# Will this change to a Trainium2 kernel pass its check?

The kernel runs 3 model parts in a row (beit, qwen317, starcoder3) on the 8 cores of one Trainium2 chip. It is written with Tile and Bass and kept as a source tree under src/, which a build step joins into one file. The check builds it, runs it in the instruction-level simulator with the race detector on, and compares the outputs with a reference. The source before the change passes.

## The change

~~~diff
--- a/src/order/qwen.py
+++ b/src/order/qwen.py
@@ -84,7 +84,7 @@
     at = b_mlp.down(k, at._replace(w=beit_down), 2, 4, turned2, 30)
     nc.sync.wait_ge(*attention_done)
     up = [load for i, gate in enumerate((None, None, (s.pw, 2 * at.w))) for load in star.loads(k, i, gate)]
-    stream.issue(k, up, pauses={4: (s.pw, 2 * w + 6), 8: (s.pw, 2 * w + 11)})
+    stream.issue(k, up, pauses={4: (s.pw, 2 * w + 11)})
     norm.table(k)
     step[0] = at
     q_mlp.block(k, w + 2, w, 0, 1, 0, 13, normed)
@@ -97,7 +97,7 @@
     q_mlp.block(k, w, w, 1, 0, 0, 14, normed, {8: rstd(1, 35)})
     q_mlp.block(k, w, w, 1, 0, 1, 14, normed)
     nc.sync.wait_ge(s.pw, 2 * w + 2)
-    stream.issue(k, [load for i in range(3, 6) for load in star.loads(k, i, None)], pauses={2: (s.sent[16], 16)})
+    stream.issue(k, [load for i in (3, 4) for load in star.loads(k, i, None)], pauses={2: (s.sent[16], 16)})
     def arrive():
         norm.table(k)
         n = step[0].n
--- a/src/order/star.py
+++ b/src/order/star.py
@@ -55,15 +55,16 @@
         for x in (15, 16):
             eng.wait_ge(s.sent[x], 16)
     b_mlp.send(k, 12, REST, [beit_down])
-    stream.issue(k, star.loads(k, 6, (s.pw, 2 * step[0].w + 1)))
+    stream.issue(k, star.loads(k, 5, (s.pw, 2 * step[0].w + 1)))
+    stream.issue(k, star.loads(k, 6, None))
     down(0, 0, 21, between=rest(0, made))
+    b_mlp.send(k, 12, REST, [beit_down])
     y1 = all_rows(t.qy[:], t.qrows[:32, :2048], y1_done[0], (by_act, by_dve))
     nc.scalar.wait_ge(*y1[0])
     nc.scalar.copy(t.qrows[:32, 2048:], t.qrows[:32, :1024]).then_inc(s.res2, 1)
     for gate in y1:
         nc.gpsimd.wait_ge(*gate)
     first.send(k, [((), 20, first.rows_of(k.y[1]), t.qrows[:32, :2048])])
-    down(0, 1, 22)
     made = step[0].w
     step[0] = step[0]._replace(w=made + 1)
     s_mlp.block(k, made, 1, 0, 18)
@@ -72,14 +73,15 @@
     s_mlp.block(k, made, 1, 1, 18, {12: turn(1, made)})
     s_mlp.activate(k, made, 1, 1)
     y0 = all_rows(t.by[:], t.brows[:], (s.nd, step[0].dve), (by_dve,))
-    down(0, 2, 23)
+    down(0, 1, 22)
     nc.tensor.wait_ge(*y1[1])
     nc.tensor.wait_ge(s.res2, 1)
     landed(k, nc.tensor, "sbias")
     leave(0, 0, 21)
+    first.send(k, [(y0, 19, first.rows_of(k.y[0]), t.brows[:]), *s_tok.piece(k, 0, gates[0])])
+    down(0, 2, 23)
+    down(1, 0, 24, between=rest(1, made))
     leave(0, 1, 22)
-    first.send(k, [(y0, 19, first.rows_of(k.y[0]), t.brows[:]), *s_tok.piece(k, 0, gates[1])])
-    down(1, 0, 24, between=rest(1, made))
     down(1, 1, 25)
     leave(0, 2, 23)
     first.send(k, s_tok.piece(k, 1, gates[2]))
--- a/src/starcoder3/plan.py
+++ b/src/starcoder3/plan.py
@@ -17,9 +17,9 @@
     *stack(Q + 61_440, 6, 7, ("shidt", [128, 2, 768], BF)),
     *stack(A + 42_752, 7, 7, ("srows", [80, 6, 512], BF)),
     *stack(Q + 73_728, 7, 7, ("sgot", [128, 2, 3072], BF)),
-    *stack(arena.BEIT_W, 7, 7, *((f"sout{i}", [128, 2, n, 512], BF) for i, n in enumerate((2, 1, 1, 1, 1)))),
+    *stack(arena.BEIT_W, 7, 7, *((f"sout{i}", [128, 2, n, 512], BF) for i, n in enumerate((1, 2, 1, 1, 1)))),
 ]
-PIECES = ((0, 2, 27), (2, 3, 28), (3, 4, 29), (4, 5, 32), (5, 6, 33))
+PIECES = ((0, 1, 27), (1, 3, 28), (3, 4, 29), (4, 5, 32), (5, 6, 33))
 UNDER_OUT = ("qact", "qhr", "qhidt", "qn", "qsw", "qv", "qkt", "qp", "bqkv_w", "bo_w", "bup_w", "bdown_w", "sup1_w")
 def loads(k, part, gate):
     up, t = k.ins["starcoder3_w_up"], k.t
~~~

## Review

No result has been printed yet. The change moves loads, sends, down and leave calls in src/order/star.py and resizes the sout pieces in src/starcoder3/plan.py. What order of calls and gates does src/order/star.py hold before the change?

~~~text
$ cat -n src/order/star.py | sed -n '1,80p'
1	from src.beit import mlp as b_mlp
2	from src.beit.config import REST
3	from src.common import first, norm, stream
4	from src.common.evac import by_act, by_dve
5	from src.common.rows import rows
6	from src.common.stream import landed
7	from src.qwen317 import tokens as q_tok
8	from src.starcoder3 import mlp as s_mlp, plan as star, tokens as s_tok
9	def mlp(k, at, beit_down):
10	    nc, s, t = k.nc, k.s, k.t
11	    step, turned = [at], []
12	    def turn(m, made):
13	        def stage():
14	            turned.append(step[0].n)
15	            step[0] = s_mlp.turn(k, step[0], m, made, 0)
16	        return stage
17	    def rest(m, made):
18	        def stage():
19	            n = step[0].n
20	            step[0] = s_mlp.turn(k, step[0], m, made, 1)
21	            nc.tensor.wait_ge(s.fn[n % 4], n // 4 + 1)
22	        return stage
23	    def enter():
24	        n = step[0].n
25	        y1_done.append((s.fn[n % 4], n // 4 + 1))
26	        step[0] = s_tok.arrive_sum(k, q_tok.leave(k, step[0], 1, 16), 1, n)
27	    def center():
28	        step[0] = s_tok.arrive_center(k, step[0], 1)
29	    def finish():
30	        step[0] = s_tok.arrive_finish(k, step[0], 1, 18)
31	        b_mlp.table(k)
32	        s_mlp.activate(k, step[0].w, 0, 0)
33	    def up0():
34	        w = step[0].w
35	        s_mlp.block(k, w, 0, 0, 17, {16: enter, 22: center})
36	        s_mlp.block(k, w, 0, 1, 17, {5: finish})
37	        s_mlp.activate(k, w, 0, 1)
38	        turn(0, w)()
39	        step[0] = step[0]._replace(w=w + 1)
40	        return w
41	    def down(m, i, *xs, **more):
42	        w = step[0].w
43	        s_mlp.down(k, step[0], m, i, turned[m], xs, **more)
44	        step[0] = step[0]._replace(w=w + 1)
45	    def leave(m, i, x, last=None):
46	        step[0], there = s_tok.leave(k, step[0], m, i, (x, last or x))
47	        gates.append(there)
48	    def all_rows(y, out, ready, copies):
49	        n = step[0].n
50	        step[0] = rows(k, step[0], y, out, ready, copies)
51	        return [(s.fn[q % 4], q // 4 + 1) for q in range(n, step[0].n)]
52	    y1_done, gates = [], []
53	    made = up0()
54	    for eng in (nc.scalar, nc.vector):
55	        for x in (15, 16):
56	            eng.wait_ge(s.sent[x], 16)
57	    b_mlp.send(k, 12, REST, [beit_down])
58	    stream.issue(k, star.loads(k, 6, (s.pw, 2 * step[0].w + 1)))
59	    down(0, 0, 21, between=rest(0, made))
60	    y1 = all_rows(t.qy[:], t.qrows[:32, :2048], y1_done[0], (by_act, by_dve))
61	    nc.scalar.wait_ge(*y1[0])
62	    nc.scalar.copy(t.qrows[:32, 2048:], t.qrows[:32, :1024]).then_inc(s.res2, 1)
63	    for gate in y1:
64	        nc.gpsimd.wait_ge(*gate)
65	    first.send(k, [((), 20, first.rows_of(k.y[1]), t.qrows[:32, :2048])])
66	    down(0, 1, 22)
67	    made = step[0].w
68	    step[0] = step[0]._replace(w=made + 1)
69	    s_mlp.block(k, made, 1, 0, 18)
70	    s_mlp.activate(k, made, 1, 0)
71	    step[0] = b_mlp.leave(k, step[0], (12,), REST, 0)
72	    s_mlp.block(k, made, 1, 1, 18, {12: turn(1, made)})
73	    s_mlp.activate(k, made, 1, 1)
74	    y0 = all_rows(t.by[:], t.brows[:], (s.nd, step[0].dve), (by_dve,))
75	    down(0, 2, 23)
76	    nc.tensor.wait_ge(*y1[1])
77	    nc.tensor.wait_ge(s.res2, 1)
78	    landed(k, nc.tensor, "sbias")
79	    leave(0, 0, 21)
80	    leave(0, 1, 22)
~~~

Line 57 of src/order/star.py calls b_mlp.send for exchange 12, and the change would issue that call twice: it keeps this one and adds a second one after down(0, 0, 21). What does send in src/beit/mlp.py write, and what does leave wait for?

~~~text
$ cat -n src/beit/mlp.py | sed -n '1,80p'
1	from src.beit import residual
2	from src.beit.config import EPS, WIDTH
3	from src.beit.plan import tiles_of, vec
4	from src.common import exchange, norm, project
5	from src.common.arena import narrow
6	from src.common.evac import by_dve
7	from src.common.matmul import accumulate, fold
8	from src.common.stream import landed
9	from src.common.types import AF
10	def table(k):
11	    k.nc.scalar.preload_act_table_set("gelu_apprx_tanh_and_others")
12	def own(k, tiles):
13	    return slice(16 * tiles[0], 16 * tiles[-1] + 16)
14	def enter_sum(k, at, x_in, tiles, place):
15	    nc, t, n, o = k.nc, k.t, at.n, own(k, tiles)
16	    for x in x_in:
17	        nc.tensor.wait_ge(k.s.got[x], 16)
18	    sums = fold(k, n, [tiles_of(k, "bgot", (m,))[:, 0, :] for m in tiles], 8)
19	    at = residual.add(k, at._replace(n=n + 1), n, sums, "ls_a", o.start, o.stop, t.bxt[:, o, :], place)
20	    return norm.ln_sum(k, at, t.bxt[:, o, :], place)
21	def enter_center(k, at, tiles, place, step=None):
22	    return norm.ln_center(k, at, k.t.bxt[:, own(k, tiles), :], WIDTH, place, step)
23	def enter_finish(k, at, tiles, place, step=None):
24	    o = own(k, tiles)
25	    at = norm.ln_finish(k, at, vec(k, "g_m"), vec(k, "b_m"), WIDTH, EPS, k.t.bhs[:, o, :], place, step)
26	    return residual.add_bias(k, at, o.start, o.stop), at.dve
27	def gather(k, x, tiles, step):
28	    k.nc.gpsimd.wait_ge(k.s.nd, step)
29	    exchange.gather(k, x, tiles_of(k, "bhall", tiles).rearrange("p (m r t) c -> p m r (t c)", r=8, t=16),
30	                    k.t.bhs[:, own(k, tiles), :].rearrange("p (m t) c -> p m (t c)", t=16))
31	def up(k, at, m, x):
32	    nc, s, t, n = k.nc, k.s, k.t, at.n
33	    nc.tensor.wait_ge(s.got[x], 16)
34	    landed(k, nc.tensor, "bup_w")
35	    nc.tensor.wait_ge(s.fn[n % 4], n // 4)
36	    accumulate(k, narrow(k, n), lambda j: tiles_of(k, "bhall", (m,))[:, :, j], lambda j: t.bup_w[:, j, :], 8, t.brow[:]).then_inc(s.pn, 1)
37	    return at._replace(n=n + 1)
38	def activate(k, i, n, after=None):
39	    nc, s = k.nc, k.s
40	    if after is not None:
41	        nc.scalar.wait_ge(s.pn, after + 1)
42	    nc.scalar.wait_ge(s.pn, n + 1)
43	    nc.scalar.activation(k.t.bhr[:, i % 2, :], narrow(k, n), AF.Gelu_apprx_tanh).then_inc(s.fn[n % 4], 1)
44	def turn(k, at, i, made, copy=by_dve):
45	    project.turn(k, at.n, k.t.bhr[:, i % 2, :], range(4), k.t.bhidt[:, i % 2, :], (k.s.fn[made % 4], made // 4 + 1), copy)
46	    return at._replace(n=at.n + 1)
47	def down(k, at, m, i, turned, sent, halves=(0, 1)):
48	    t = k.t
49	    if 0 in halves:
50	        landed(k, k.nc.tensor, "bdown_w")
51	        k.nc.tensor.wait_ge(k.s.fn[turned % 4], turned // 4 + 1)
52	    project.down(k, at.w, lambda c: t.bhidt[:, i % 2, c * 128:c * 128 + 128], lambda c, cols: t.bdown_w[:, c, cols], 4,
53	                 tiles_of(k, "bpart", (m,))[:, 0, :], ((k.s.sent[sent], 16),), halves)
54	    return at._replace(w=at.w + (1 in halves))
55	def send(k, x, tiles, ends):
56	    for w in ends:
57	        k.nc.gpsimd.wait_ge(k.s.fw[w % 2], 2 * (w // 2) + 2)
58	    exchange.scatter(k, x, tiles_of(k, "bgot" if tiles[0] >= 3 else "blate", tiles), tiles_of(k, "bpart", tiles))
59	def leave(k, at, x_in, tiles, place):
60	    t, n, o = k.t, at.n, own(k, tiles)
61	    for x in x_in:
62	        k.nc.tensor.wait_ge(k.s.got[x], 16)
63	    got = tiles_of(k, "bgot" if tiles[0] >= 3 else "blate", tiles)
64	    sums = fold(k, n, [got[:, i, :] for i in range(len(tiles))], 8)
65	    return residual.add(k, at._replace(n=n + 1), n, sums, "ls_m", o.start, o.stop, t.by[:, o, :], place)
~~~

send at lines 55-58 of src/beit/mlp.py waits on s.fw and calls exchange.scatter, and leave waits for s.got[x] at 16. The doubled call repeats scatter on 12. Which semaphores does exchange.scatter raise?

~~~text
$ cat -n src/common/exchange.py | sed -n '1,80p'
1	def scatter(k, x, out, in_):
2	    return k.nc.gpsimd.remote_dma_broadcast_einops(
3	        out, in_, remote_sem=k.s.got[x], local_sem=k.s.sent[x], rearrange="R (S p) m f -> S (R p) m f", sizes={"p": 16})
4	def gather(k, x, out, in_):
5	    return k.nc.gpsimd.remote_dma_broadcast_einops(
6	        out, in_, remote_sem=k.s.got[x], local_sem=k.s.sent[x], repeat="R p m f -> S p m R f")
7	def grant(k, c):
8	    return k.nc.gpsimd.remote_sem_update_broadcast(remote_sem=k.s.credit[c], local_sem=k.s.credit_sent[c])
~~~

The change turns PIECES into widths 1, 2, 1, 1, 1 with the same exchange numbers 27, 28, 29, 32, 33. What do src/starcoder3/plan.py lines say of loads, of the sout sizes and of which weights lie where?

~~~text
$ cat -n src/starcoder3/plan.py | sed -n '1,70p'
1	from src.common import arena
2	from src.common.arena import stack
3	from src.common.stream import by_features, by_rows
4	from src.common.types import BF
5	A, Q = arena.ACTS, arena.QWEN_W
6	ROWS = [
7	    *stack(14_848, 0, 9, ("srow", [1, 768], BF)),
8	    *stack(17_664, 0, 9, ("pick", [33, 32], BF)),
9	    *stack(Q, 4, 7, ("sup0_w", [128, 16, 768], BF)),
10	    *stack(arena.BEIT_W + 12_288, 5, 7, ("sup1_w", [128, 8, 768], BF)),
11	    *stack(Q + 24_576, 6, 7, *((f"sdown{i}_w", [128, 6, 1024], BF) for i in range(3))),
12	    *stack(A + 10_240, 5, 6, ("shall0", [128, 128, 24], BF)),
13	    *stack(Q + 89_088, 6, 7, ("shall1", [128, 128, 24], BF)),
14	    *stack(A + 37_376, 5, 7, ("shs", [128, 32, 24], BF)),
15	    *stack(Q + 86_016, 6, 7, ("shr", [128, 2, 768], BF)),
16	    *stack(A, 7, 7, ("spart", [128, 2, 3072], BF)),
17	    *stack(Q + 61_440, 6, 7, ("shidt", [128, 2, 768], BF)),
18	    *stack(A + 42_752, 7, 7, ("srows", [80, 6, 512], BF)),
19	    *stack(Q + 73_728, 7, 7, ("sgot", [128, 2, 3072], BF)),
20	    *stack(arena.BEIT_W, 7, 7, *((f"sout{i}", [128, 2, n, 512], BF) for i, n in enumerate((2, 1, 1, 1, 1)))),
21	]
22	PIECES = ((0, 2, 27), (2, 3, 28), (3, 4, 29), (4, 5, 32), (5, 6, 33))
23	UNDER_OUT = ("qact", "qhr", "qhidt", "qn", "qsw", "qv", "qkt", "qp", "bqkv_w", "bo_w", "bup_w", "bdown_w", "sup1_w")
24	def loads(k, part, gate):
25	    up, t = k.ins["starcoder3_w_up"], k.t
26	    if part < 2:
27	        chunks = [d for h in range(2) for d in by_features(t.sup0_w[:, 8 * h:8 * h + 8, :], up, h, 2)]
28	        yield f"sup{part}", (chunks[:5], chunks[5:])[part], gate
29	    elif part == 2:
30	        yield "sup2", by_features(t.sup1_w, up, 2, 2), gate
31	        yield "sbias", [(t.qrows[32:33, :], k.ins["starcoder3_b_down"][:].unsqueeze(0))], None
32	    else:
33	        i = max(0, part - 4)
34	        rows = by_rows(getattr(t, f"sdown{i}_w"), k.ins["starcoder3_w_down"], i, 0)
35	        yield f"sdown{i}" if part > 3 else "sdown", (rows[:3], rows[3:], rows, rows)[part - 3], gate
36	def up_weight(k, j, cols):
37	    return k.t.sup0_w[:, j, cols] if j < 16 else k.t.sup1_w[:, j - 16, cols]
~~~

The change issues s_tok.piece(k, 0) with gates[0] in place of gates[1], and before leave(0, 1, 22). How does src/starcoder3/tokens.py fill the sout tiles, index PIECES and form the gate that leave returns?

~~~text
$ cat -n src/starcoder3/tokens.py | sed -n '1,80p'
1	from src.common import exchange, first, norm
2	from src.common.arena import wide
3	from src.common.evac import by_act, by_dve
4	from src.qwen317.plan import vec
5	from src.qwen317.tokens import spread
6	from src.starcoder3.config import EPS, TWICE, WIDTH
7	from src.starcoder3.plan import PIECES
8	def own(k, m):
9	    return k.t.qy[:, 16 * m:16 * m + 16, :]
10	def arrive_sum(k, at, m, n):
11	    k.nc.vector.wait_ge(k.s.fn[n % 4], n // 4 + 1)
12	    return norm.ln_sum(k, at, own(k, m), twice=TWICE)
13	def arrive_center(k, at, m):
14	    return norm.ln_center(k, at, own(k, m), WIDTH, twice=TWICE)
15	def arrive_finish(k, at, m, x):
16	    nc, s, t = k.nc, k.s, k.t
17	    out = t.shs[:, 16 * m:16 * m + 16, :]
18	    at = norm.ln_finish(k, at, vec(k, "starcoder3_g_m"), vec(k, "starcoder3_b_m"), WIDTH, EPS, out, twice=TWICE)
19	    nc.gpsimd.wait_ge(s.nd, at.dve)
20	    exchange.gather(k, x, spread((t.shall0, t.shall1)[m][:]), out.rearrange("p (m t) c -> p m (t c)", t=16))
21	    return at
22	def leave(k, at, m, i, xs):
23	    nc, s, t, w = k.nc, k.s, k.t, at.w
24	    nc.tensor.wait_ge(s.fw[w % 2], 2 * (w // 2))
25	    bank = lambda h: wide(k, w)[64 * h:64 * h + 16, 512 * h:512 * h + 512]
26	    cols = lambda h: slice(1024 * i + 512 * h, 1024 * i + 512 * h + 512)
27	    for h in range(2):
28	        nc.tensor.matmul(bank(h), t.pick[:, 16 * m:16 * m + 16], t.qrows[:, cols(h)], start=True, stop=False)
29	    for h in range(2):
30	        nc.tensor.wait_ge(s.got[xs[h]], 16)
31	        nc.tensor.matmul(bank(h), t.sel[:], t.sgot[:, m, cols(h)], start=False, stop=True).then_inc(s.pw, 1)
32	        if h:
33	            nc.scalar.wait_ge(s.fw[w % 2], 2 * (w // 2) + 1)
34	        (by_act if h else by_dve)(k, t.srows[64 * h:64 * h + 16, 3 * m + i, :], bank(h), (s.pw, 2 * w + 1 + h), s.fw[w % 2])
35	    return at._replace(w=w + 1), [(s.fw[w % 2], 2 * (w // 2) + 1 + h) for h in range(2)]
36	def piece(k, i, gates):
37	    a, b, x = PIECES[i]
38	    flat = lambda v: v.rearrange("p i f -> p (i f)")
39	    return [([gates[h]], x, first.tokens_of(flat(getattr(k.t, f"sout{i}")[:, h])), flat(k.t.srows[64 * h:64 * h + 16, a:b, :])) for h in range(2)]
~~~

The change also moves the load of part 5 from src/order/qwen.py to src/order/star.py and alters the pauses of a stream.issue. What does src/common/stream.py do with loads, gates and pauses, and on which queue?

~~~text
$ cat -n src/common/stream.py | sed -n '1,80p'
1	from src.common.sems import LOADS
2	def issue(k, loads, depth=LOADS, pauses={}):
3	    nc, ring, base = k.nc, k.s.ld, k.dmas
4	    for name, dmas, gate in loads:
5	        if gate is not None:
6	            nc.sync.wait_ge(*gate)
7	        for dst, src in dmas:
8	            i = k.dmas
9	            if i - base in pauses:
10	                nc.sync.wait_ge(*pauses[i - base])
11	            if i >= depth:
12	                nc.sync.wait_ge(ring[(i - depth) % LOADS], 16 * ((i - depth) // LOADS + 1))
13	            nc.sync.dma_start(dst, src).then_inc(ring[i % LOADS], 16)
14	            k.dmas = i + 1
15	        k.load[name] = (k.dmas - min(len(dmas), LOADS), k.dmas)
16	def landed(k, eng, *names):
17	    for name in names:
18	        for i in range(*k.load[name]):
19	            eng.wait_ge(k.s.ld[i % LOADS], 16 * (i // LOADS + 1))
20	def by_features(dst, w, h, n=1):
21	    rows = w.rearrange("(h p j) n -> h p j n", p=128, j=8)
22	    return [(dst[:, j:j + n, :], rows[h, :, j:j + n, :]) for j in range(0, 8, n)]
23	def by_rows(dst, w, block, to=None):
24	    part = lambda b: slice(1024 * b, 1024 * b + 1024)
25	    rows = w.rearrange("(c p) n -> c p n", p=128)
26	    return [(dst[:, c, part(block if to is None else to)], rows[c, :, part(block)]) for c in range(rows.shape[0])]
~~~

The first hunk of the change touches src/order/qwen.py near lines 84 to 90, where the pause before DMA 4 goes from 2 * w + 6 to 2 * w + 11 and the one at 8 goes away. What work and loads stand around these lines?

~~~text
$ cat -n src/order/qwen.py | sed -n '50,125p'
50	    at = q_tok.enter(k, at, 0, 10, 13, 34)
51	    n = at.n
52	    at = q_attn.turn(k, at, 1)
53	    at = q_attn.mix(k, at, 1, n)
54	    warm(k, at.n, 1)
55	    n = at.n - 1
56	    at = q_attn.project(k, at, 1, n, 11)
57	    done = (s.pw, 2 * at.w)
58	    b_mlp.table(k)
59	    two = at.n
60	    at = b_mlp.up(k, at, 2, 31)
61	    b_mlp.activate(k, 4, two, turned0)
62	    warm(k, at.n, 5)
63	    return at, done, two
64	def mlp(k, at, attention_done, two):
65	    nc, s = k.nc, k.s
66	    step, turned = [at], []
67	    def turn(m, made):
68	        def stage():
69	            turned.append(step[0].n)
70	            step[0] = q_mlp.turn(k, step[0], m, made, 0)
71	        return stage
72	    def rstd(m, xs):
73	        def stage():
74	            step[0] = q_mlp.rstd(k, step[0], m, xs)
75	        return stage
76	    normed = lambda: step[0].norm
77	    w = at.w
78	    norm.table(k)
79	    q_mlp.block(k, w, w, 0, 0, 0, 13, normed, {8: rstd(0, 34)})
80	    turned2 = step[0].n
81	    at = q_tok.enter(k, b_mlp.turn(k, step[0], 4, two), 1, 11, 14, 35)
82	    q_mlp.block(k, w, w, 0, 0, 1, 13, normed)
83	    beit_down = w + 1
84	    at = b_mlp.down(k, at._replace(w=beit_down), 2, 4, turned2, 30)
85	    nc.sync.wait_ge(*attention_done)
86	    up = [load for i, gate in enumerate((None, None, (s.pw, 2 * at.w))) for load in star.loads(k, i, gate)]
87	    stream.issue(k, up, pauses={4: (s.pw, 2 * w + 6), 8: (s.pw, 2 * w + 11)})
88	    norm.table(k)
89	    step[0] = at
90	    q_mlp.block(k, w + 2, w, 0, 1, 0, 13, normed)
91	    q_mlp.block(k, w + 2, w, 0, 1, 1, 13, normed, {8: turn(0, w + 2)})
92	    w = w + 1
93	    at = q_mlp.down(k, step[0]._replace(w=w + 2), 0, w + 1, turned[0], 10)
94	    q_attn.send(k, 15, 0, (at.w - 2, at.w - 1))
95	    w = at.w
96	    step[0] = at
97	    q_mlp.block(k, w, w, 1, 0, 0, 14, normed, {8: rstd(1, 35)})
98	    q_mlp.block(k, w, w, 1, 0, 1, 14, normed)
99	    nc.sync.wait_ge(s.pw, 2 * w + 2)
100	    stream.issue(k, [load for i in range(3, 6) for load in star.loads(k, i, None)], pauses={2: (s.sent[16], 16)})
101	    def arrive():
102	        norm.table(k)
103	        n = step[0].n
104	        step[0] = s_tok.arrive_sum(k, q_tok.leave(k, step[0], 0, 15), 0, n)
105	    def center():
106	        step[0] = s_tok.arrive_center(k, step[0], 0)
107	    def finish():
108	        step[0] = s_tok.arrive_finish(k, step[0], 0, 17)
109	    q_mlp.block(k, w + 1, w, 1, 1, 0, 14, normed, {8: arrive, 14: center})
110	    q_mlp.block(k, w + 1, w, 1, 1, 1, 14, normed, {6: finish, 10: turn(1, w + 1)})
111	    at = q_mlp.down(k, step[0]._replace(w=w + 2), 1, w + 1, turned[1], 11)
112	    q_attn.send(k, 16, 1, (at.w - 2, at.w - 1))
113	    return at, beit_down
~~~

leave in the star phase uses s.fw[w % 2] and banks by w; the change reorders w of down and leave. What do src/starcoder3/mlp.py block, activate, turn and down wait for and write, and what gates spart?

~~~text
$ cat -n src/starcoder3/mlp.py | sed -n '1,60p'
1	from src.common import exchange, project
2	from src.common.arena import wide
3	from src.common.matmul import accumulate, accumulate_begin
4	from src.common.stream import landed
5	from src.common.types import AF
6	from src.starcoder3.config import CHUNKS
7	from src.starcoder3.plan import up_weight
8	def block(k, w, m, h, x, between={}):
9	    nc, s, t = k.nc, k.s, k.t
10	    a, b = (0, 512, 768)[h:h + 2]
11	    bank, cols = wide(k, w)[:, a:b], slice(a, b)
12	    if h == 0:
13	        nc.tensor.wait_ge(s.got[x], 16)
14	        landed(k, nc.tensor, "sup0", "sup1", "sup2")
15	        nc.tensor.wait_ge(s.fw[w % 2], 2 * (w // 2))
16	    left, right, first = lambda j: (t.shall0, t.shall1)[m][:, :, j], lambda j: up_weight(k, j, cols), 0
17	    for j in sorted(between):
18	        accumulate_begin(k, bank, left, right, j, first)
19	        between[j]()
20	        first = j
21	    accumulate(k, bank, left, right, CHUNKS, t.srow[:, cols], first).then_inc(s.pw, 1)
22	def activate(k, w, m, h):
23	    nc, s = k.nc, k.s
24	    a, b = (0, 512, 768)[h:h + 2]
25	    nc.scalar.wait_ge(s.pw, 2 * w + 1 + h)
26	    nc.scalar.activation(k.t.shr[:, m, a:b], wide(k, w)[:, a:b], AF.Gelu_apprx_tanh).then_inc(s.fw[w % 2], 1)
27	def turn(k, at, m, made, piece):
28	    project.turn(k, at.n, k.t.shr[:, m, :], (range(4), range(4, 6))[piece], k.t.shidt[:, m, :], (k.s.fw[made % 2], 2 * (made // 2) + 1 + piece))
29	    return at._replace(n=at.n + 1)
30	def down(k, at, m, i, turned, xs, between=None):
31	    nc, s, t, w = k.nc, k.s, k.t, at.w
32	    weight, piece = getattr(t, f"sdown{i}_w"), slice(1024 * i, 1024 * i + 1024)
33	    landed(k, nc.tensor, *(("sdown", "sdown0") if i == 0 else (f"sdown{i}",)))
34	    nc.tensor.wait_ge(s.fn[turned % 4], turned // 4 + 1)
35	    project.down(k, w, lambda c: t.shidt[:, m, c * 128:c * 128 + 128], lambda c, cols: weight[:, c, cols], 6,
36	                 t.spart[:, m, piece], early=4 * (between is not None), between=between, ordered=len(xs) > 1)
37	    size = 1024 // len(xs)
38	    for j, x in enumerate(xs):
39	        part = slice(1024 * i + j * size, 1024 * i + j * size + size)
40	        nc.gpsimd.wait_ge(s.fw[w % 2], 2 * (w // 2) + 2 * (j + 1) // len(xs))
41	        exchange.scatter(k, x, t.sgot[:, m:m + 1, part], t.spart[:, m:m + 1, part])
42	    return at._replace(w=w + 1)
~~~

The doubled scatter reads bpart REST again. Where do bpart and blate REST tiles lie and how does tiles_of choose them, in src/beit/plan.py?

~~~text
$ cat -n src/beit/plan.py | sed -n '1,65p'
1	from concourse import bass
2	from src.common import arena
3	from src.common.arena import stack
4	from src.common.stream import by_features, by_rows
5	from src.common.types import BF, F32
6	VECTORS = ("g_a", "b_a", "b_o", "ls_a", "g_m", "b_m", "b_down", "ls_m")
7	ROWS = [
8	    *stack(1_920, 0, 9, ("bvec", [128, 64], BF), ("bvecf", [128, 64], F32), ("lsbo", [128, 8], F32), ("lsbd", [128, 8], F32),
9	           ("mx", [128, 8], F32), ("rs", [128, 8], F32), ("nsum", [128, 64], F32), ("nrstd", [128, 64], F32),
10	           ("bst", [128, 2, 2, 6], F32), ("bmv", [128, 5, 2], F32), ("brs", [128, 5], F32), ("brow", [1, 512], BF)),
11	    *stack(arena.BEIT_W, 0, 1, ("bqkv_w", [128, 3, 8, 128], BF), ("bo_w", [128, 1024], BF)),
12	    *stack(arena.BEIT_W + 8_192, 0, 4, ("bup_w", [128, 8, 512], BF), ("bdown_w", [128, 4, 1024], BF)),
13	    *stack(arena.ACTS, 0, 0, ("bx", [128, 5, 1024], BF), ("bh0", [128, 8, 640], BF), ("bxn", [128, 2, 1024], BF)),
14	    *stack(arena.ACTS, 1, 2, ("bgot_r", [128, 3, 1024], BF)),
15	    *stack(6_144, 4, 7, ("blate", [128, 3, 1024], BF)),
16	    *stack(arena.ACTS + 6_144, 1, 2, ("bgot_l", [128, 2, 1024], BF)),
17	    *stack(arena.ACTS + 10_240, 1, 4, ("bhall_r", [128, 384, 8], BF)),
18	    *stack(arena.ACTS + 16_384, 1, 2, ("bhall_l", [128, 256, 8], BF)),
19	    *stack(arena.ACTS + 20_480, 1, 1, ("bpts", [128, 2, 640], BF), ("bmixq", [128, 128], BF), ("bmix", [128, 128], BF)),
20	    *stack(arena.ACTS + 24_576, 0, 4, ("bpart_r", [128, 3, 1024], BF)),
21	    *stack(arena.ACTS + 30_720, 0, 2, ("bpart_l", [128, 2, 1024], BF)),
22	    *stack(arena.ACTS + 34_816, 0, 7, ("bxt", [128, 80, 8], F32)),
23	    *stack(arena.ACTS + 37_376, 0, 4, ("bhs", [128, 80, 8], BF)),
24	    *stack(arena.ACTS + 38_656, 0, 1, ("bqkv", [128, 5, 384], BF), ("bqkt", [128, 3, 640], BF), ("bpos", [128, 2, 1152], BF), ("bp", [128, 2, 2, 640], BF)),
25	    *stack(arena.ACTS + 38_656, 2, 4, ("bhr", [128, 2, 512], BF), ("bhidt", [128, 2, 512], BF)),
26	    *stack(arena.ACTS + 56_064, 0, 0, ("bxr", [80, 1024], BF), ("bbias", [1, 384], BF)),
27	    *stack(arena.ACTS + 56_064, 1, 7, ("nx", [128, 512], F32), ("nsq", [128, 512], F32)),
28	    *stack(16_384, 2, 9, ("by", [128, 80, 8], BF)),
29	    *stack(arena.ACTS + 60_160, 5, 9, ("brows", [80, 1024], BF)),
30	]
31	def loads(k, part):
32	    ins, t = k.ins, k.t
33	    x = lambda m: (f"bx{m}", [(t.bx[:, m, :], ins["beit_x"][m * 128:m * 128 + 128, :])], None)
34	    if part == 0:
35	        for m in range(2):
36	            yield x(m)
37	        for i, n in enumerate("qkv"):
38	            yield f"bw{n}", [(t.bqkv_w[:, i], ins[f"beit_w_{n}"].rearrange("(p j) n -> p j n", j=8))], None
39	        for m in range(2, 5):
40	            yield x(m)
41	        return
42	    rows = [ins["beit_pos_bias"][e:e + 1, 0:1152] for e in range(2)]
43	    yield "bpos", [(t.bpos[:, e, :], bass.AP(row.tensor, row.offset, [[1, 128], [1, 1152]])) for e, row in enumerate(rows)], None
44	    yield "bo_w", [(t.bo_w[:], ins["beit_w_o"][:, :])], None
45	def own_rows(k, eng):
46	    pid = eng.partition_id()
47	    for m in range(5):
48	        eng.dma_start(k.t.bxr[16 * m:16 * m + 16, :], k.ins["beit_x"][bass.ds(pid * 16 + m * 128, 16), :]).then_inc(k.s.own, 16)
49	def mlp_loads(k):
50	    ins, t = k.ins, k.t
51	    yield "bup_w", by_features(t.bup_w, ins["beit_w_up"], 0, 2), None
52	    yield "bdown_w", by_rows(t.bdown_w, ins["beit_w_down"], 0), None
53	def vec(k, name, f32=True):
54	    i = VECTORS.index(name)
55	    return (k.t.bvecf if f32 else k.t.bvec)[:, 8 * i:8 * i + 8]
56	def tiles_of(k, name, tiles):
57	    if name == "blate":
58	        return k.t.blate[:]
59	    last = tiles[0] >= 3
60	    whole = getattr(k.t, f"{name}_{'l' if last else 'r'}")[:]
61	    size = whole.shape[1] // (2 if last else 3)
62	    a = tiles[0] - 3 * last
63	    return whole[:, a * size:(a + len(tiles)) * size, :]
~~~

s_mlp.down and b_mlp.down both call project.down, and s_mlp.down passes it early, between and ordered. What does src/common/project.py wait for and increment around those arguments?

~~~text
$ cat -n src/common/project.py | sed -n '1,60p'
1	from src.common.arena import narrow16, wide
2	from src.common.evac import by_act, by_dve
3	from src.common.matmul import accumulate, accumulate_begin, flip
4	def turn(k, n, rows, blocks, out, ready, copy=by_dve):
5	    k.nc.tensor.wait_ge(*ready)
6	    flip(k, n, rows, blocks)
7	    copy(k, out[:, 128 * blocks[0]:128 * blocks[-1] + 128], narrow16(k, n)[:, :128 * len(blocks)], (k.s.pn, n + 1), k.s.fn[n % 4])
8	def down(k, w, left, right, n, out, after=(), halves=(0, 1), early=0, between=None, ordered=False):
9	    nc, s = k.nc, k.s
10	    part = lambda h: slice(512 * h, 512 * h + 512)
11	    if 0 in halves:
12	        nc.tensor.wait_ge(s.fw[w % 2], 2 * (w // 2))
13	    if early:
14	        for h in halves:
15	            accumulate_begin(k, wide(k, w)[:, part(h)], left, lambda c: right(c, part(h)), early)
16	        between()
17	    for h in halves:
18	        cols = part(h)
19	        accumulate(k, wide(k, w)[:, cols], left, lambda c: right(c, cols), n, first=early).then_inc(s.pw, 1)
20	        for gate in after:
21	            (nc.scalar if h else nc.vector).wait_ge(*gate)
22	        if h and ordered:
23	            nc.scalar.wait_ge(s.fw[w % 2], 2 * (w // 2) + 1)
24	        (by_act if h else by_dve)(k, out[:, cols], wide(k, w)[:, cols], (s.pw, 2 * w + 1 + h), s.fw[w % 2])
~~~

scatter in src/common/exchange.py lines 1-3 raises s.got[12] on the receivers and s.sent[12] locally, without a count of uses; a doubled send adds a second set. Which lines of docs/ speak of two writes of one queue?

~~~text
$ grep -rnE 'race detector|[Rr]ace (check|report)|unordered|increments? (from|of) (two|different|several)|same queue|FIFO' docs
(library or docs, not printed)
~~~

Line 427 of docs/trainium-docs/engines/05-dma-engines.md names the completion semaphore as the order between dependent DMAs. Does its surrounding text treat two unwaited writes of one issuing queue to one address as ordered?

~~~text
$ cat -n docs/trainium-docs/engines/05-dma-engines.md | sed -n '415,436p'
(library or docs, not printed)
~~~

Lines 423-427 of docs/trainium-docs/engines/05-dma-engines.md say that, inside a single queue of an SDMA engine, the end of a later transfer does not show that an earlier one is done writing; they have the issuer wait for the first transfer's semaphore ahead of a dependent one. The second send has no wait on s.sent[12] ahead of it. Does the check report the two writes to blate, or the wait on got[12]?

## Verdict

1. The change resizes sout and PIECES, moves loads and down calls, and issues b_mlp.send(k, 12, REST, ...) a second time after down(0, 0, 21).
2. Pieces close: piece 0 is row 0, written by leave(0, 0) and gated by gates[0]; piece 1 is rows 1 and 2, gated by gates[2], with each half copied on one engine in order (tokens.py 34, 39). The sout widths still sum to six.
3. Loads close: sdown1 moves behind pw 2w+1 of down(0, 0), later than before, and down(0, 1) now follows block 1. The pause 2w+11 counts the BEIT down as well as blocks and downs of the Qwen MLP, and these need no sup load.
4. Banks close: each block (at h == 0), down and leave waits for fw at 2*(w//2), and w still follows tensor order. Scatter 22 precedes leave(0, 1), so no cycle appears.
5. The second send closes nowhere. Before, one scatter wrote blate, and leave read it after got[12] reached 16 (mlp.py 61-65). Now a second scatter writes the same blate on each receiver. Its only wait is fw of beit_down (mlp.py 57), already met; neither sent[12] nor a credit stands between.
6. The second write is thus unordered with the first write and with the fold's read. The wait at 16 of 32 is also ambiguous. The memory conflict likely is met first, when the second transfer lands: data race.

Forecast: data race.

## The check

~~~text
tile_stack_beit_qwen317_starcoder3.py: 40 modules, 1536 lines
E   concourse.bass_interp.WorkerRaceCondition: Worker process crashed during simulation: 1 (exit code 1), 2 (exit code 1), 3 (exit code 1), 4 (exit code 1), 5 (exit code 1), 6 (exit code 1), 7 (exit code 1), 8 (exit code 1)
E   Worker 1 raised bass_rust.RaceCondition: Multi-core race on timed_kernel/blate_122: prior op issued by core 0, current op issued by core 0 (detected on core 0)
E   WRITE(timed_kernel/blate_122) without proper synchronization with prior op WRITE(timed_kernel/blate_122) that updates got12 to 2, but this WRITE only waited on got12 >= 0.
E   Prior Instruction I-2611 :  PL RemoteDMABroadcastHostgenTriggerAnt wait:S[fw1]>=20 out=[dt.bfloat16@timed_kernel/blate_122_set:[[3072, 128], [1, 3072]]] in=[dt.bfloat16@timed_kernel/bpart_r_129_set:[[3072, 128], [1, 3072]]] contiguous_bytes=6144 remote_sem=152 remote_sem_name=got12 local_sem_update=SyncUpdate(sync_type='semaphore', id=189, ant_name='sent12', update_mode='sem-add-imm', update_value=16, update_reg=None) src_stride_d=4194304 src_stride_i=262144 src_stride_j=0 dst_stride_s=4194304 dst_stride_i=262144 dst_stride_j=0 dim_i=16 dim_j=1 dst_shared=False cce=0 cce_dtype=0 replica_group_size=8 port_peer_only=False  layer=timed_kernel
E   Current Instruction I-2671 :  PL RemoteDMABroadcastHostgenTriggerAnt wait:S[fw1]>=20 out=[dt.bfloat16@timed_kernel/blate_122_set:[[3072, 128], [1, 3072]]] in=[dt.bfloat16@timed_kernel/bpart_r_129_set:[[3072, 128], [1, 3072]]] contiguous_bytes=6144 remote_sem=152 remote_sem_name=got12 local_sem_update=SyncUpdate(sync_type='semaphore', id=189, ant_name='sent12', update_mode='sem-add-imm', update_value=16, update_reg=None) src_stride_d=4194304 src_stride_i=262144 src_stride_j=0 dst_stride_s=4194304 dst_stride_i=262144 dst_stride_j=0 dim_i=16 dim_j=1 dst_shared=False cce=0 cce_dtype=0 replica_group_size=8 port_peer_only=False  layer=timed_kernel
E   Prior WRITE AP: PhysicalAccessPattern(ap=[[3072, 16], [1, 3072]], offset=0, dtype=dt.bfloat16, dynamic_ap_info=None, memref='timed_kernel/blate_122', memsetref='timed_kernel/blate_122_set', shape_register=None, bass_ap=None)
E   Current WRITE AP: PhysicalAccessPattern(ap=[[3072, 16], [1, 3072]], offset=0, dtype=dt.bfloat16, dynamic_ap_info=None, memref='timed_kernel/blate_122', memsetref='timed_kernel/blate_122_set', shape_register=None, bass_ap=None)
E   Shadow view of prior WRITE:1331
E   Shadow view of current WRITE:1331
E   Prior Instruction Traceback:
E     File "test_sim_stack_beit_qwen317_starcoder3.py", line 1161, in test_tile_stack_beit_qwen317_starcoder3
E       _rtest()
E     File "test_sim_stack_beit_qwen317_starcoder3.py", line 867, in test_tile_stack_beit_qwen317_starcoder3
E       _ret = tile_stack_beit_qwen317_starcoder3_kernel(tc, ins, outs)
E     File "src/main.py:14, in tile_stack_beit_qwen317_starcoder3_kernel
E       schedule__run(tc, ins, outs)
E     File "src/schedule.py:25, in schedule__run
E       order_star__mlp(k, at, beit_down)
E     File "src/order/star.py:57, in order_star__mlp
E       beit_mlp__send(k, 12, beit_config__REST, [beit_down])
E     File "src/beit/mlp.py:58, in beit_mlp__send
E       common_exchange__scatter(k, x, beit_plan__tiles_of(k, "bgot" if tiles[0] >= 3 else "blate", tiles), beit_plan__tiles_of(k, "bpart", tiles))
E     File "src/common/exchange.py:2, in common_exchange__scatter
E       return k.nc.gpsimd.remote_dma_broadcast_einops(
E     File "concourse/bass.py", line 830, in remote_dma_broadcast_einops
E   Current Instruction Traceback:
E     File "test_sim_stack_beit_qwen317_starcoder3.py", line 1161, in test_tile_stack_beit_qwen317_starcoder3
E       _rtest()
E     File "test_sim_stack_beit_qwen317_starcoder3.py", line 867, in test_tile_stack_beit_qwen317_starcoder3
E       _ret = tile_stack_beit_qwen317_starcoder3_kernel(tc, ins, outs)
E     File "src/main.py:14, in tile_stack_beit_qwen317_starcoder3_kernel
E       schedule__run(tc, ins, outs)
E     File "src/schedule.py:25, in schedule__run
E       order_star__mlp(k, at, beit_down)
E     File "src/order/star.py:61, in order_star__mlp
E       beit_mlp__send(k, 12, beit_config__REST, [beit_down])
E     File "src/beit/mlp.py:58, in beit_mlp__send
E       common_exchange__scatter(k, x, beit_plan__tiles_of(k, "bgot" if tiles[0] >= 3 else "blate", tiles), beit_plan__tiles_of(k, "bpart", tiles))
E     File "src/common/exchange.py:2, in common_exchange__scatter
...
E     File "concourse/bass.py", line 830, in remote_dma_broadcast_einops
E   caused by RuntimeError: in instruction I-2671: OpDebugInfo(OpDebugInfoData { op_name: None, tensorizer_id: None, filename: Some("tile_stack_beit_qwen317_starcoder3.py"), lineno: Some(292), bass_funcname: Some("common_exchange__scatter"), kernel_name: Some("test_tile_stack_beit_qwen317_starcoder3:timed_kernel"), 
E   (The other workers' errors are in this exception's `raised`, and on stderr.)
1 failed
~~~

## Finding the cause

The check reported two unordered writes to blate on core 0, by I-2611 from line 57 and I-2671 from line 61 of src/order/star.py. The semaphore wait at got12 was not the first report. Which exact lines surround both sends in the changed file?

~~~text
$ cat -n src/order/star.py | sed -n '52,92p'
52	    y1_done, gates = [], []
53	    made = up0()
54	    for eng in (nc.scalar, nc.vector):
55	        for x in (15, 16):
56	            eng.wait_ge(s.sent[x], 16)
57	    b_mlp.send(k, 12, REST, [beit_down])
58	    stream.issue(k, star.loads(k, 5, (s.pw, 2 * step[0].w + 1)))
59	    stream.issue(k, star.loads(k, 6, None))
60	    down(0, 0, 21, between=rest(0, made))
61	    b_mlp.send(k, 12, REST, [beit_down])
62	    y1 = all_rows(t.qy[:], t.qrows[:32, :2048], y1_done[0], (by_act, by_dve))
63	    nc.scalar.wait_ge(*y1[0])
64	    nc.scalar.copy(t.qrows[:32, 2048:], t.qrows[:32, :1024]).then_inc(s.res2, 1)
65	    for gate in y1:
66	        nc.gpsimd.wait_ge(*gate)
67	    first.send(k, [((), 20, first.rows_of(k.y[1]), t.qrows[:32, :2048])])
68	    made = step[0].w
69	    step[0] = step[0]._replace(w=made + 1)
70	    s_mlp.block(k, made, 1, 0, 18)
71	    s_mlp.activate(k, made, 1, 0)
72	    step[0] = b_mlp.leave(k, step[0], (12,), REST, 0)
73	    s_mlp.block(k, made, 1, 1, 18, {12: turn(1, made)})
74	    s_mlp.activate(k, made, 1, 1)
75	    y0 = all_rows(t.by[:], t.brows[:], (s.nd, step[0].dve), (by_dve,))
76	    down(0, 1, 22)
77	    nc.tensor.wait_ge(*y1[1])
78	    nc.tensor.wait_ge(s.res2, 1)
79	    landed(k, nc.tensor, "sbias")
80	    leave(0, 0, 21)
81	    first.send(k, [(y0, 19, first.rows_of(k.y[0]), t.brows[:]), *s_tok.piece(k, 0, gates[0])])
82	    down(0, 2, 23)
83	    down(1, 0, 24, between=rest(1, made))
84	    leave(0, 1, 22)
85	    down(1, 1, 25)
86	    leave(0, 2, 23)
87	    first.send(k, s_tok.piece(k, 1, gates[2]))
88	    down(1, 2, 26, 36)
89	    for i, xs in enumerate(((24,), (25,), (26, 36))):
90	        leave(1, i, *xs)
91	    nc.gpsimd.wait_ge(s.sent[36], 16)
92	    first.send(k, [p for i in range(3) for p in s_tok.piece(k, 2 + i, gates[3 + i])])
~~~

The printed lines 57 and 61 of src/order/star.py hold the same b_mlp.send for exchange 12, with loads and down(0, 0, 21) between and no wait on s.sent[12]. Does the kernel pass once line 61 is gone, with the new load order, down order and sout pieces kept?

The message names two WRITEs to blate_122 issued by core 0: I-2611, from src/order/star.py line 57, and I-2671, from line 61. Both are the scatter of exchange 12, both wait only for fw1 >= 20, and both add to got12 and sent12. The second write had waited on got12 >= 0, so nothing proved that the first had landed. Between the lines stand two stream.issue calls and down(0, 0, 21), and neither holds back gpsimd until the first scatter has landed. Line 57 already waits for the BEIT down result in src/beit/mlp.py line 57, and leave at star.py line 72 waits for got12 at 16. The line that the change added at 61 set off the race by sending the same tiles again.

~~~diff
--- a/src/order/star.py
+++ b/src/order/star.py
@@ -58,7 +58,6 @@
     stream.issue(k, star.loads(k, 5, (s.pw, 2 * step[0].w + 1)))
     stream.issue(k, star.loads(k, 6, None))
     down(0, 0, 21, between=rest(0, made))
-    b_mlp.send(k, 12, REST, [beit_down])
     y1 = all_rows(t.qy[:], t.qrows[:32, :2048], y1_done[0], (by_act, by_dve))
     nc.scalar.wait_ge(*y1[0])
     nc.scalar.copy(t.qrows[:32, 2048:], t.qrows[:32, :1024]).then_inc(s.res2, 1)
~~~

With one scatter for exchange 12, blate has one writer per sending core and got12 ends at 16, so the reported race should be gone. The check likely passes, since the reordered leaves, loads and pieces showed no open hazard in the lines read.

~~~text
tile_stack_beit_qwen317_starcoder3.py: 40 modules, 1535 lines
Relative error of output 0 in the simulator: 3.348e-03
Relative error of output 1 in the simulator: 4.890e-03
Relative error of output 2 in the simulator: 5.459e-03
1 passed
~~~

## Why

The change left b_mlp.send for exchange 12 at line 57 of src/order/star.py and added the same call at line 61. Both scatter bpart_r into blate, add to got12 and sent12, and wait for fw1 >= 20. No wait on sent[12] or got[12] stands on gpsimd between them, and the check raised RaceCondition on two WRITEs to blate, I-2611 and I-2671, both issued by core 0. Removing line 61 alone made the check pass, with the moved loads, downs and sout pieces kept. The runs do not isolate whether the read of blate by leave, or its wait for got12 at 16, would also have been reported.

In these runs, one scatter of exchange 12 into blate from each core held, while a second one, issued with no wait for the first to land, failed.

Read before the verdict: src/order/star.py:1-80, src/beit/mlp.py:1-80, src/common/exchange.py:1-80, src/starcoder3/plan.py:1-70, src/starcoder3/tokens.py:1-80, src/common/stream.py:1-80, src/order/qwen.py:50-125, src/starcoder3/mlp.py:1-60, src/beit/plan.py:1-65, src/common/project.py:1-60, docs/trainium-docs/engines/05-dma-engines.md:415-436.
